# Will this change to a Trainium2 kernel pass its check?

The kernel runs 3 model parts in a row (starcoder3, gmlpb, pe) on the 8 cores of one Trainium2 chip. It is written with Tile and Bass and kept as a source tree under src/, which a build step joins into one file. The check builds it, runs it in the instruction-level simulator with the race detector on, and compares the outputs with a reference. The source before the change passes.

## The change

~~~diff
--- a/src/common/rope.py
+++ b/src/common/rope.py
@@ -1,33 +1,34 @@
 from src.common.banks import half
 from src.common.kit import ALU
-def table(s, raw, loaded, tiles, width, twice, wide, ring, out):
-    dve, pe = s.dve, s.pe
-    i, w = wide.take(dve)
+def tables(s, raws, loaded, tiles, width, twice, wides, ring, outs):
+    dve, pe, act, marks = s.dve, s.pe, s.act, []
     dve.wait(loaded)
-    if twice:
-        parts = [w[:, :, h * width : (h + 1) * width] for h in range(2)]
-    else:
-        v = w.rearrange("p t (h c two) -> p t h c two", h=2, two=2)
-        parts = [v[:, :, h, :, e] for h in range(2) for e in range(2)]
-    for part in parts:
-        mark = dve.mark(dve.e.tensor_copy(part, raw))
-    b, ps = ring.take(pe)
-    pe.wait(mark, s.m["ident"])
-    for t in range(tiles):
-        last = pe.e.transpose(half(ps)[:, t * 128 : (t + 1) * 128], w[:, t], s.c["ident"])
-    done = pe.mark(last)
-    wide.give(i, done)
-    dve.wait(done)
-    mark = dve.mark(dve.e.tensor_copy(out.rearrange("f (p t) -> f t p", t=tiles), half(ps)[:, : tiles * 128].rearrange("f (t p) -> f t p", t=tiles)))
-    ring.give(b, mark)
-    return mark
+    for raw, w in zip(raws, wides):
+        if twice:
+            parts = [w[:, :, h * width : (h + 1) * width] for h in range(2)]
+        else:
+            v = w.rearrange("p t (h c two) -> p t h c two", h=2, two=2)
+            parts = [v[:, :, h, :, e] for h in range(2) for e in range(2)]
+        for part in parts:
+            mark = dve.mark(dve.e.tensor_copy(part, raw))
+        marks.append(mark)
+    for w, out, mark in zip(wides, outs, list(marks)):
+        b, ps = ring.take(pe)
+        pe.wait(mark, s.m["ident"])
+        for t in range(tiles):
+            last = pe.e.transpose(half(ps)[:, t * 128 : (t + 1) * 128], w[:, t], s.c["ident"])
+        act.wait(pe.mark(last))
+        src = half(ps)[:, : tiles * 128].rearrange("f (t p) -> f t p", t=tiles)
+        marks.append(act.mark(act.e.copy(out.rearrange("f (p t) -> f t p", t=tiles), src)))
+        ring.give(b, marks[-1])
+    return marks
 def apply(s, rot, rot_ready, q, ready, cos, sin, tables, out, ring, temps):
     dve, pe, n = s.dve, s.pe, q.shape[1]
     b, ps = ring.take(pe)
     pe.wait(ready, rot_ready)
     turned = pe.mark(pe.e.matmul(ps[:, :n], lhsT=rot, rhs=q, start=True, stop=True))
     i, a = temps[0].take(dve)
-    dve.wait(ready, tables)
+    dve.wait(ready, *tables)
     m1 = dve.mark(dve.e.tensor_tensor(a[:, :n], q, cos, ALU.mult))
     j, c = temps[1].take(dve)
     dve.wait(turned)
--- a/src/pe/mlp.py
+++ b/src/pe/mlp.py
@@ -45,13 +45,12 @@
     bias = (s.c["ones"][96:97, :48], s.rows_c[96:97, :], s.m["ebd"])
     b, ps, mark = fold_halves(s, s.egot[:48], 48, 512, [s.m["egot", 0], s.m["egot", 1]], ring, bias)
     dve.wait(mark, s.m["els_m"], s.m["ex2s"], *s.m["down_over"])
-    halves = [slice(512 * j, 512 * j + 512) for j in range(2)]
-    for j, js in enumerate(halves):
-        marks.append(dve.mark(dve.e.tensor_tensor(s.y2[:, js], ps[64 * j : 64 * j + 48, :], s.elm[:, js], ALU.mult)))
-    ring.give(b, marks[1])
-    for j, js in enumerate(halves):
-        dve.wait(marks[j])
-        marks[j] = dve.mark(dve.e.tensor_tensor(s.y2[:, js], s.y2[:, js], s.ex2s.rearrange("p R f -> p (R f)")[:, js], ALU.add))
     out = s.all2[:, :].rearrange("(i s p) f -> s i p f", s=8, p=16)
+    for j in range(2):
+        js = slice(512 * j, 512 * j + 512)
+        m = dve.mark(dve.e.tensor_tensor(s.y2[:, js], ps[64 * j : 64 * j + 48, :], s.elm[:, js], ALU.mult))
+        dve.wait(m)
+        marks.append(dve.mark(dve.e.tensor_tensor(s.y2[:, js], s.y2[:, js], s.ex2s.rearrange("p R f -> p (R f)")[:, js], ALU.add)))
+    ring.give(b, m)
     s.m["all2"] = s.exchange.to_root("y2", lambda rank: out[rank], s.y2, marks)
 
--- a/src/pe/order.py
+++ b/src/pe/order.py
@@ -29,26 +29,24 @@
             attend.product(s, (u - 5) // 3, mr)
         if 2 <= u < 8:
             attend.turn(s, u - 2, tr)
-        if u in (3, 4):
-            down.own(s, u - 2, 0, 80, B(0), s.act)
-    attend.send(s, [s.m["folded", 1], s.m["folded", 2]])
+    attend.send(s, s.m["part_sent", 1])
     fill(s, 99)
     s.m["down_over"] = [(s.pe, s.pe.n)]
-    down.send_rows(s, 1)
     down.send(s, 4, after=s.m["emixall"])
     for t in range(3):
         out.tile(s, t, B(1, 2))
     out.send_stats(s)
     out.send_x2(s, B(3))
-    down.own(s, 3, 0, 80, B(0), s.act)
-    down.own(s, 4, 0, 80, B(0), s.act)
-    down.send_rows(s, 2)
+    for j in (1, 2, 3):
+        down.own(s, j, 0, 80, B(0, 5), s.act)
+    down.send_rows(s, 1)
     down.send(s, 5, after=s.m["eh2"])
     out.weight_sums(s, B(4))
     mlp.up(s, B(1, 2, 3, 4), lambda: out.statistics(s, [B(6), B(7)]))
     out.send_residual(s)
     mlp.down(s, B(4, 5, 6, 7))
-    down.own(s, 5, 0, 80, B(0), s.act)
-    down.send_rows(s, 3)
+    for j in (4, 5):
+        down.own(s, j, 0, 80, B(0, 5), s.act)
+    down.send_rows(s, 2)
     mlp.own(s, B(1, 2))
 
--- a/src/pe/plan.py
+++ b/src/pe/plan.py
@@ -30,7 +30,7 @@
     s.eraw = [g.take(f"eraw{i}", [128, TILES, 32]) for i in range(2)]
     q = region(s, "G", s.xown_byte, s.xown_byte + 4096)
     r = region(s, "G", s.xown_byte + 8192, s.q_byte)
-    s.ewide = Ring([r.take("ewide0", [128, TILES, 128])])
+    s.ewide = [r.take("ewide0", [128, TILES, 128]), region(s, "A", 17408).take("ewide1", [128, TILES, 128])]
     s.e_rope = [Ring([x.take(f"erope_{n}{i}", [128, T]) for i in range(2)]) for n, x in zip("sab", (q, q, r))]
     s.est, s.egot_st, s.etot = q.take("est", [128, TILES, 2], F32), q.take("egot_st", [128, 8, TILES, 2], F32), q.take("etot", [128, TILES, 2], F32)
     s.etmp = Ring([region(s, "A", 3072 * i).take(f"etmp{i}", [128, 2, T], F32) for i in range(2)])
--- a/src/pe/qkv.py
+++ b/src/pe/qkv.py
@@ -4,8 +4,7 @@
 from src.common.vectors import col
 from src.pe.config import N, SCALE, T, TILES
 def tables(s, ring):
-    for raw, out in zip(s.eraw, (s.ecos, s.esin)):
-        s.m["etables"] = rope.table(s, raw, s.m["etab"], TILES, 32, False, s.ewide, ring, out)
+    s.m["etables"] = rope.tables(s, s.eraw, s.m["etab"], TILES, 32, False, s.ewide, ring, (s.ecos, s.esin))
 def block(s, name, ring):
     pe = s.pe
     i, ps = ring.take(pe)
--- a/src/schedule.py
+++ b/src/schedule.py
@@ -1,7 +1,6 @@
 from contextlib import ExitStack
 from src.common import consts, vectors
 from src.common.banks import Banks
-from src.common.clock import Ring
 from src.common.kit import F32
 from src.common.plan import region
 from src.common.state import State
@@ -35,7 +34,7 @@
     s.eps, s.bq_scaled = g.take("eps", [128, 1], F32), g.take("bq_scaled", [128, 3], F32)
     s.ga, s.ba = g.take("ga", [128, 24]), g.take("ba", [128, 24])
     early = s.early = region(s, "A")
-    s.wide = Ring([early.take(f"wide{i}", [128, 5, 128]) for i in range(2)])
+    s.wide = [early.take(f"wide{i}", [128, 5, 128]) for i in range(2)]
     s.raw_tables = [early.take(n + "_raw", [128, 5, 64]) for n in ("cos", "sin")]
     first.place(s)
     out.place(s)
--- a/src/star/down.py
+++ b/src/star/down.py
@@ -3,15 +3,17 @@
 from src.common.plan import region
 from src.star.config import N, CHUNKS, TILES, D
 GROUPS = ((0, 1), (1, 2), (3, 3))
-ROWS = ((0, 1), (1, 2), (3, 2), (5, 1))
+ROWS = ((0, 1), (1, 3), (4, 2))
 def place(s):
     s.wd = region(s, "B").take("wd", [128, 6, D])
     e = region(s, "E")
     one = e.take("part1", [128, TILES, 1024])
     s.bd80 = region(s, "E").take("bd80", [80, D])
     s.part = [region(s, "E", 10240).take("part0", [128, TILES, 512]), one, e.take("part2", [128, TILES, 1536])]
-    s.got0 = region(s, "G", s.xown_byte).take("got0", [80, 8, 512])
-    s.got = region(s, "D").take("got", [80, 8, 1536])
+    s.got = [region(s, "G", s.xown_byte).take("got0", [80, 8, 512])]
+    s.got += [region(s, "D", 8192 * j).take(f"got{j + 1}", [80, 8, 512]) for j in range(3)]
+    s.got += [region(s, "E").take("got4", [80, 8, 512])]
+    s.got += [region(s, "B", 24576).take("got5", [80, 8, 512])]
     s.y0 = region(s, "C").take("y0", [80, D])
     s.all0 = [s.nc.dram_tensor(f"all0_{r}", [640, 512 * n], s.y0.dtype) for r, (_, n) in enumerate(ROWS)]
 def load(s, after):
@@ -41,23 +43,20 @@
     mark = clock.mark(clock.e.copy(out, ps) if clock is s.act else clock.e.tensor_copy(out, ps))
     ring.give(b, mark)
     s.m.setdefault(("partial", g), {})[j, t] = mark
-def _landing(s, j):
-    at = 512 * ((j - 1) % 3)
-    return s.got[:, :, at : at + 512] if j else s.got0
 def send(s, j, t0=0, n=TILES, after=None):
     g, first = next((i, f) for i, (f, w) in enumerate(GROUPS) if f <= j < f + w)
     at = slice(512 * (j - first), 512 * (j - first) + 512)
     marks = [m for (jj, t), m in s.m["partial", g].items() if jj == j and t0 <= t < t0 + n]
     if (j, t0) == (0, 0):
         marks.append(s.exchange.signal("free", [s.m["residual_sent"], *s.m["h_read"]]))
-    out = _landing(s, j)[16 * t0 : 16 * (t0 + n)]
+    out = s.got[j][16 * t0 : 16 * (t0 + n)]
     mark = s.exchange.scatter(f"dn{j}_{t0}", out, s.part[g][:, t0 : t0 + n, at], "R (S p) i f -> S (i p) R f", [*marks, after])
     s.m.setdefault(("got", j), []).append(mark)
     s.m.setdefault(("part_sent", g), []).append(s.exchange.read)
 def own(s, j, first, last, ring, clock):
     js = slice(j * 512, (j + 1) * 512)
     res = (s.c["ident"][:last, :last], s.x2s.rearrange("p R f -> p (R f)")[:last, js], s.m["x2b"])
-    b, ps, mark = fold(s, _landing(s, j), last, s.m["got", j], ring, [res])
+    b, ps, mark = fold(s, s.got[j], last, s.m["got", j], ring, [res])
     clock.wait(mark)
     out, src = s.y0[first:last, js], ps[first:last]
     done = clock.mark(clock.e.copy(out, src) if clock is s.act else clock.e.tensor_copy(out, src))
--- a/src/star/first.py
+++ b/src/star/first.py
@@ -29,11 +29,13 @@
     s.m["wq"] += [s.stream.load(s.wq[:, k], s.ins[N + "w_q"].rearrange("(p k) n -> p k n", p=128)[:, k])] * 6
 def _load_x(s, t):
     i, slot, free = s.x.open()
-    s.m["x"][t] = (i, slot, s.stream.load(slot, s.ins[N + "x"][t * 128 : (t + 1) * 128, :], free))
+    cuts = (0, D // 2, D) if t == 0 else (0, D)
+    src = s.ins[N + "x"][t * 128 : (t + 1) * 128, :]
+    s.m["x"][t] = (i, slot, [s.stream.load(slot[:, a:b], src[:, a:b], free) for a, b in zip(cuts, cuts[1:])])
 def stats(s, t):
     dve, act, (_, x, loaded), sm = s.dve, s.act, s.m["x"][t], s.ln_small[:, t]
-    dve.wait(loaded)
     for k in range(6):
+        dve.wait(loaded[-1] if k > 2 else loaded[0])
         last = dve.e.bn_stats(sm[:, 6 * k : 6 * k + 6], x[:, k * 512 : (k + 1) * 512])
     dve.wait(dve.mark(last))
     mv = dve.mark(dve.e.bn_aggr(sm[:, 36:38], sm[:, 0:36].rearrange("p (a b) -> p a b", b=6)))
@@ -41,7 +43,7 @@
     s.m["ln_sd", t] = act.mark(act.e.activation(sm[:, 38:39], sm[:, 37:38], ACT.Sqrt, bias=s.eps, scale=1.0))
 def sums_on_act(s, t):
     act, (_, x, loaded), sm = s.act, s.m["x"][t], s.ln_small[:, t]
-    act.wait(loaded)
+    act.wait(*loaded)
     act.wait(act.mark(act.e.activation(s.ln_junk, x, ACT.Copy, accum_out=sm[:, 40:41])))
     s.m["ln_sums"] = act.mark(act.e.activation(s.ln_junk, x, ACT.Square, accum_out=sm[:, 41:42]))
 def stats_from_sums(s, t):
--- a/src/star/order.py
+++ b/src/star/order.py
@@ -43,10 +43,8 @@
             vectors.turn(s, s.turn_ring)
             qkv.scale_bias(s)
         if k == 16:
-            for raw, o in zip(s.raw_tables, (s.cos, s.sin)):
-                s.m["tables"] = rope.table(s, raw, s.m["tables_raw"], 5, 64, True, s.wide, s.turn_ring, o)
+            s.m["tables"] = rope.tables(s, s.raw_tables, s.m["tables_raw"], 5, 64, True, s.wide, s.turn_ring, (s.cos, s.sin))
     out.load(s, s.pid["sp"])
-    up.load(s, 0, 12, [s.m["tables"], s.m["wkv_own"], (s.dve, s.m["xn", 4][1])])
     s.m["rows_gone"] = [(s.dve, s.dve.n), (s.pe, s.pe.n)]
     first.gain(s, 1, 4)
     qkv.send_kv(s, 0, *accs[3], B(3))
@@ -58,7 +56,7 @@
     qkv.send_kv(s, 1, *next(qkv.block(s, 1, None, accs)), accs)
     for part in qkv.block(s, 1, 0, accs):
         pass
-    up.load(s, 12, 24, [s.m["kv_all", 0], s.m["kv_all", 1]])
+    up.load(s, [*s.m["tables"], (s.dve, s.m["xn", 4][1]), s.m["kv_all", 0], s.m["kv_all", 1]])
     qkv.evacuate(s, 1, 0, *part, accs)
     qkv.rotate(s, 1, 0, s.flip_ring)
     qkv.receive_kv(s, 0)
--- a/src/star/up.py
+++ b/src/star/up.py
@@ -6,8 +6,8 @@
     s.wu = region(s, "A").take("wu", [128, 24, 768])
     q = region(s, "G", s.q_byte)
     s.hid = q.take("hid", [128, 6, T])
-def load(s, first, last, after):
-    s.m["wu"] = [*s.m.get("wu", []), *s.stream.slices(s.wu[:, first:last], rows(s.ins[N + "w_up"])[:, first:last], 4, after)]
+def load(s, after):
+    s.m["wu"] = s.stream.slices(s.wu, rows(s.ins[N + "w_up"]), 4, after)
 def block(s, c, m, ring):
     f, n = CHUNKS[c]
     t0, w = f * 128, n * 128
~~~

## Review

The change moves landing tiles, rope tables and the weight load. Which files does src/ hold, so that the placement code can be opened?

~~~text
$ wc -l src/*
    1 src/NAME
  206 src/build.py
   33 src/common/arena.py
   21 src/common/banks.py
   41 src/common/clock.py
   26 src/common/consts.py
   63 src/common/exchange.py
   22 src/common/fold.py
    7 src/common/kit.py
   62 src/common/norm.py
   14 src/common/plan.py
   40 src/common/rope.py
   40 src/common/softmax.py
   19 src/common/state.py
   20 src/common/stream.py
   34 src/common/vectors.py
    2 src/gmlp/config.py
   59 src/gmlp/enter.py
   64 src/gmlp/gate.py
   41 src/gmlp/order.py
   48 src/gmlp/plan.py
   17 src/gmlp/pos.py
   17 src/main.py
   34 src/pe/attend.py
    5 src/pe/config.py
   37 src/pe/enter.py
   56 src/pe/mlp.py
   53 src/pe/order.py
   61 src/pe/out.py
   53 src/pe/plan.py
   41 src/pe/qkv.py
   66 src/schedule.py
   60 src/star/attend.py
    7 src/star/config.py
   71 src/star/down.py
   87 src/star/first.py
   38 src/star/norm2.py
  146 src/star/order.py
   37 src/star/out.py
  101 src/star/qkv.py
   23 src/star/up.py
 1873 total
~~~

The change edits pe/order.py at its folds and sends. What is the whole order of the pe program?

~~~text
$ cat -n src/pe/order.py | sed -n '1,53p'
1	from src.common import consts
2	from src.pe import attend, enter, mlp, out, plan, qkv
3	from src.star import down
4	from src.star.order import fill
5	def run(s):
6	    B = s.banks.ring
7	    consts.build_late(s)
8	    qkv.tables(s, B(1, 2))
9	    fill(s, 3)
10	    enter.own_columns(s, s.pid["pool"])
11	    plan.store_y1(s)
12	    enter.normalise(s, [B(i) for i in (1, 2, 3, 4)])
13	    for j in (1, 2, 3):
14	        down.send(s, j, after=s.m["all1", 0])
15	    big, small = B(1, 2), B(3, 4)
16	    sr, tr, mr = B(6, 7), B(3, 4), B(5)
17	    k, q = qkv.block(s, "w_k", big), qkv.block(s, "w_q", big)
18	    qkv.evacuate(s, "w_k", k, big, small)
19	    v = qkv.block(s, "w_v", big)
20	    qkv.evacuate(s, "w_q", q, big, small)
21	    qkv.evacuate(s, "w_v", v, big, small)
22	    for u in range(9):
23	        if u < 6:
24	            attend.scores(s, u, sr)
25	            attend.soften(s, u, sr)
26	        if u == 1:
27	            qkv.turn_v(s, small)
28	        if u in (5, 8):
29	            attend.product(s, (u - 5) // 3, mr)
30	        if 2 <= u < 8:
31	            attend.turn(s, u - 2, tr)
32	        if u in (3, 4):
33	            down.own(s, u - 2, 0, 80, B(0), s.act)
34	    attend.send(s, [s.m["folded", 1], s.m["folded", 2]])
35	    fill(s, 99)
36	    s.m["down_over"] = [(s.pe, s.pe.n)]
37	    down.send_rows(s, 1)
38	    down.send(s, 4, after=s.m["emixall"])
39	    for t in range(3):
40	        out.tile(s, t, B(1, 2))
41	    out.send_stats(s)
42	    out.send_x2(s, B(3))
43	    down.own(s, 3, 0, 80, B(0), s.act)
44	    down.own(s, 4, 0, 80, B(0), s.act)
45	    down.send_rows(s, 2)
46	    down.send(s, 5, after=s.m["eh2"])
47	    out.weight_sums(s, B(4))
48	    mlp.up(s, B(1, 2, 3, 4), lambda: out.statistics(s, [B(6), B(7)]))
49	    out.send_residual(s)
50	    mlp.down(s, B(4, 5, 6, 7))
51	    down.own(s, 5, 0, 80, B(0), s.act)
52	    down.send_rows(s, 3)
53	    mlp.own(s, B(1, 2))
~~~

The change puts ewide1 in region A at 17408. Which tiles does pe/plan.py place, and at which bytes?

~~~text
$ cat -n src/pe/plan.py | sed -n '1,53p'
1	from src.common import softmax
2	from src.common.clock import Ring
3	from src.common.kit import F32, rows
4	from src.common.plan import region
5	from src.pe.config import N, T, D, TILES
6	def place(s):
7	    f, a, c, b = region(s, "F"), region(s, "A"), region(s, "C", 6144), region(s, "B")
8	    s.ew = {n: f.take("e" + n, [128, k, m]) for n, k, m in (("w_k", 8, 128), ("w_q", 8, 128), ("w_v", 8, 128), ("w_o", 8, 128), ("w_up", 8, 512), ("w_down", 4, D))}
9	    s.all1 = c.take("all1", [128, 4, 512])
10	    s.emixall = c.take("emixall", [128, 8, T])
11	    s.els = c.take("els", [128, 128])
12	    s.ehT, s.eh2, s.ex2s = a.take("ehT", [128, 8, T]), a.take("eh2", [128, 8, T]), a.take("ex2s", [48, 8, 128])
13	    s.eq, s.ek, s.evT = (a.take(n, [128, T]) for n in ("eq", "ek", "evT"))
14	    s.ev = a.take("ev", [128, TILES, 128])
15	    s.exn = Ring([a.take(f"exn{i}", [128, 512]) for i in range(3)])
16	    s.epT = Ring([a.take(f"epT{i}", [128, TILES, T]) for i in range(2)])
17	    s.e_soft = softmax.rings(a, "esm", T)
18	    s.emix, s.ehown = a.take("emix", [128, T]), a.take("ehown", [128, T])
19	    s.ex2, s.exown = a.take("ex2", [128, TILES, 128]), a.take("exown", [128, TILES, 128])
20	    s.ehid = a.take("ehid", [128, 4, T])
21	    s.ehn = Ring([a.take(f"ehn{i}", [128, 128]) for i in range(2)])
22	    s.ejunk = region(s, "F", 24 * 1024 + 1792).take("ejunk", [128, 128])
23	    s.epart, s.egot, s.y2 = b.take("epart", [128, TILES, D]), b.take("egot", [128, 8, D]), b.take("y2", [48, D])
24	    s.elm = region(s, "E", 28672).take("elm", [48, D])
25	    s.ebo = region(s, "F", 24 * 1024 + 1536).take("ebo", [1, 128])
26	    s.all2 = s.nc.dram_tensor("all2", [T, D], s.y2.dtype)
27	    s.out1 = s.nc.dram_tensor("out1", [512, 512], s.y2.dtype)
28	    g = region(s, "G", 2304, 4864)
29	    s.ecos, s.esin = g.take("ecos", [128, T]), g.take("esin", [128, T])
30	    s.eraw = [g.take(f"eraw{i}", [128, TILES, 32]) for i in range(2)]
31	    q = region(s, "G", s.xown_byte, s.xown_byte + 4096)
32	    r = region(s, "G", s.xown_byte + 8192, s.q_byte)
33	    s.ewide = Ring([r.take("ewide0", [128, TILES, 128])])
34	    s.e_rope = [Ring([x.take(f"erope_{n}{i}", [128, T]) for i in range(2)]) for n, x in zip("sab", (q, q, r))]
35	    s.est, s.egot_st, s.etot = q.take("est", [128, TILES, 2], F32), q.take("egot_st", [128, 8, TILES, 2], F32), q.take("etot", [128, TILES, 2], F32)
36	    s.etmp = Ring([region(s, "A", 3072 * i).take(f"etmp{i}", [128, 2, T], F32) for i in range(2)])
37	    s.espread = region(s, "A", 17408).take("espread", [128, 2, T], F32)
38	    s.egb, s.egw, s.evals = q.take("egb", [128, 8, 2]), q.take("egw", [128, 4, 2], F32), q.take("evals", [128, TILES, 2], F32)
39	    s.ehilo, s.erows = q.take("ehilo", [128, TILES, 2, 2]), region(s, "A", 14336).take("erows", [2, 2, T])
40	    s.esmall, s.eln = q.take("esmall", [128, 4, TILES], F32), q.take("eln", [128, TILES, 8], F32)
41	def load_early(s, after):
42	    st, ins = s.stream, s.ins
43	    s.m["etab"] = [st.load(r, ins[N + n].rearrange("(p t) w -> p t w", p=128), after) for n, r in zip(("cos", "sin"), s.eraw)]
44	    s.m["ebo"] = st.load(s.ebo, ins[N + "b_o"].unsqueeze(0))
45	    s.m["ebd"] = st.load(s.rows_c[96:97, :], ins[N + "b_down"].unsqueeze(0))
46	def load(s, names, after):
47	    s.sp.wait(after)
48	    for n in names:
49	        s.m["e", n] = s.stream.slices(s.ew[n], rows(s.ins[N + n]), 8)
50	def load_scale(s, out, name, after):
51	    s.m["e" + name] = s.stream.load(out, s.ins[N + name].partition_broadcast(out.shape[0]), [after])
52	def store_y1(s):
53	    s.m["out1"] = s.stream.load(s.out1[:, :].rearrange("(i p) f -> p i f", p=128), s.all1, [s.m["all1", 0], s.m["all1", 3]])
~~~

ewide1 in region A may meet the gmlp tiles. Which tiles does gmlp/plan.py place, and at which bytes?

~~~text
$ cat -n src/gmlp/plan.py | sed -n '1,48p'
1	from src.common.kit import BF, F32, rows
2	from src.common.plan import region
3	from src.gmlp.config import N
4	def place(s):
5	    f, c, a = region(s, "F"), region(s, "C", 6144), region(s, "A")
6	    s.win = [f.take("win0", [128, 4, 3072]), a.take("win1", [128, 4, 3072])]
7	    s.wout = [c.take("wout0", [128, 12, 512]), a.take("wout1", [128, 12, 512])]
8	    d = region(s, "D")
9	    s.wpos_raw = d.take("wpos_raw", [128, 4, 512])
10	    old = region(s, "G", s.xown_byte)
11	    s.posT = [old.take(f"posT{b}", [128, 4, 512]) for b in (0, 1)]
12	    s.gX = d.take("gX", [64, 512], F32)
13	    s.gxn, s.ghT = d.take("gxn", [64, 512]), d.take("ghT", [128, 4, 64])
14	    s.uv = d.take("uv", [128, 1536])
15	    s.sv, s.mixed = d.take("sv", [128, 4, 192]), d.take("mixed", [128, 4, 192])
16	    s.gate, s.gpT = d.take("gate", [64, 8, 192]), d.take("gpT", [128, 12, 64])
17	    s.gs = [d.take(f"gs{b}", [128, 192]) for b in (0, 1)]
18	    s.bs = [d.take(f"bs{b}", [128, 192]) for b in (0, 1)]
19	    s.rows_a, s.rows_c = d.take("rows_a", [128, 1024]), region(s, "D", 28672).take("rows_c", [128, 1024])
20	    s.y1 = region(s, "D", 27648).take("y1", [64, 512])
21	    s.gsm, s.gtmp = d.take("gsm", [128, 48], F32), d.take("gtmp", [64, 512], F32)
22	    s.bin_rows, s.bout_rows = [s.rows_a, s.rows_c], [s.rows_a[96:97, :512], s.rows_a[96:97, 512:]]
23	def load_first(s, after):
24	    st, ins = s.stream, s.ins
25	    s.m["win", 0] = st.slices(s.win[0], rows(ins[N + "w_in0"]), 1, after)
26	    s.m["wout", 0] = st.slices(s.wout[0], rows(ins[N + "w_out0"]), 6)
27	def _rows(s, out, b):
28	    return [s.stream.load(out[32 * i : 32 * i + 1, :], b[i * 1024 : (i + 1) * 1024].unsqueeze(0)) for i in range(3)]
29	def load_second(s, up_over, quiet):
30	    st, ins = s.stream, s.ins
31	    s.sp.wait(*up_over)
32	    s.m["bin", 0] = _rows(s, s.rows_a, ins[N + "b_in0"])
33	    s.sp.wait(*quiet)
34	    s.m["wpos", 0] = st.load(s.wpos_raw, rows(ins[N + "w_pos0"]))
35	    s.m["bout"] = [st.load(s.bout_rows[b], ins[N + f"b_out{b}"].unsqueeze(0)) for b in (0, 1)]
36	    s.m["gsbs"] = []
37	    for b in (0, 1):
38	        s.m["gsbs"] += [st.load(s.gs[b], ins[N + f"g_s{b}"].partition_broadcast(128)), st.load(s.bs[b], ins[N + f"b_s{b}"].partition_broadcast(128))]
39	    load_win1(s, (0, 1), None)
40	def load_win1(s, ks, after):
41	    s.sp.wait(after)
42	    w = rows(s.ins[N + "w_in1"])
43	    for k in ks:
44	        s.m.setdefault(("win", 1), []).append(s.stream.load(s.win[1][:, k : k + 1], w[:, k : k + 1]))
45	def load_rest1(s):
46	    s.m["bin", 1] = _rows(s, s.rows_c, s.ins[N + "b_in1"])
47	    s.m["wpos", 1] = s.stream.load(s.wpos_raw, rows(s.ins[N + "w_pos1"]), s.m["pos_turned", 0])
48	    s.m["wout", 1] = s.stream.slices(s.wout[1], rows(s.ins[N + "w_out1"]), 6)
~~~

These lines put ewide1 on A 17408 to 18176, under win1 slice k=2 and exn0. Open hazards: ewide1 against win1 and exn0. How do rings and waits in clock.py work?

~~~text
$ cat -n src/common/clock.py | sed -n '1,41p'
1	class Count:
2	    def __init__(self, tc, name):
3	        self.name, self.sem, self.n = name, tc.alloc_semaphore(name), 0
4	    def add(self, ins, by=1):
5	        ins.then_inc(self.sem, by)
6	        return self.expect(by)
7	    def expect(self, by):
8	        self.n += by
9	        return (self, self.n)
10	class Clock(Count):
11	    def __init__(self, tc, engine, name):
12	        super().__init__(tc, name)
13	        self.e, self.seen = engine, {}
14	    def wait(self, *marks):
15	        for mark in marks:
16	            if mark is None:
17	                continue
18	            if isinstance(mark, list):
19	                self.wait(*mark)
20	                continue
21	            count, n = mark
22	            if self.seen.get(count.name, 0) < n:
23	                self.e.wait_ge(count.sem, n)
24	                self.seen[count.name] = n
25	    def mark(self, ins):
26	        return self.add(ins)
27	class Ring:
28	    def __init__(self, slots):
29	        self.slots, self.credit, self.n = slots, [[] for _ in slots], 0
30	    def take(self, clock):
31	        i, slot, marks = self.open()
32	        clock.wait(*marks)
33	        return i, slot
34	    def open(self):
35	        i = self.n % len(self.slots)
36	        self.n += 1
37	        marks, self.credit[i] = self.credit[i], None
38	        assert marks is not None, "the slot's last readers come later in the program"
39	        return i, self.slots[i], marks
40	    def give(self, i, *marks):
41	        self.credit[i] = [*(self.credit[i] or []), *marks]
~~~

The list of 41 files names gmlp/order.py, which runs just before the pe program and reads win1. Where do the gmlp steps that read win1 stand, and when are its slices 2 and 3 loaded?

~~~text
$ cat -n src/gmlp/order.py | sed -n '1,41p'
1	from src.gmlp import enter, gate, plan, pos
2	from src.pe import plan as eplan
3	from src.star import down
4	from src.star.order import fill
5	def run(s):
6	    ring, big = s.banks.ring(1, 2), s.banks.ring(3, 4)
7	    x, ready = s.y0[:64, :512], list(s.m["y0", 0])
8	    for b in (0, 1):
9	        enter.norm_in(s, b, x, ready)
10	        fill(s, 2)
11	        if b == 0:
12	            down.own(s, 0, 64, 80, s.down_ring, s.act)
13	        enter.turn(s, b, ring)
14	        enter.project(s, b, big)
15	        if b == 0:
16	            win0_over = (s.pe, s.pe.n)
17	        pos.turn(s, b, ring, s.act)
18	        enter.send_side(s, b)
19	        if b == 0:
20	            plan.load_win1(s, (2,), s.m["sv"])
21	        else:
22	            eplan.load(s, ("w_o",), s.m["sv"])
23	        fill(s, 4 if b else 3)
24	        gate.mix(s, b, big)
25	        if b == 0:
26	            plan.load_win1(s, (3,), s.m["gate"])
27	            plan.load_rest1(s)
28	        fill(s, 2)
29	        out = (s.gX, s.y1)[b]
30	        ready = [gate.leave(s, b, ring, x, out)]
31	        if b == 0:
32	            down.send_rows(s, 0)
33	            s.sp.wait(win0_over, (s.pe, s.pe.n))
34	            eplan.load(s, ("w_k", "w_q"), None)
35	        x = out
36	    eplan.load(s, ("w_v",), s.m["gate"])
37	    gate.send(s, ready[0])
38	    eplan.load(s, ("w_up", "w_down"), s.m["all1", 0])
39	    eplan.load_scale(s, s.els, "ls_a", None)
40	    eplan.load_scale(s, s.elm, "ls_m", None)
41	    s.m["block1_over"] = [(s.pe, s.pe.n), (s.dve, s.dve.n), (s.act, s.act.n)]
~~~

ewide1 shares bytes with the exn ring, whose writers no printed line shows. Which engine writes exn in pe/enter.py, and what does it wait for before doing so?

~~~text
$ cat -n src/pe/enter.py | sed -n '1,37p'
1	from src.common import norm
2	from src.common.banks import half
3	from src.common.kit import ALU, ACT
4	from src.common.vectors import col
5	from src.pe.config import N, TILES
6	def own_columns(s, pid):
7	    from_ = s.all1[:, 0:TILES, s.ds((pid % 4) * 128, 128)]
8	    s.pool.wait(s.m["all1", 0], s.m["block1_over"])
9	    s.m["exown"] = s.pool.mark(s.pool.e.tensor_copy(s.exown, from_))
10	def normalise(s, rings):
11	    dve, pe, act = s.dve, s.pe, s.act
12	    dve.wait(s.m["all1", 0], s.m["block1_over"])
13	    for t in range(TILES):
14	        last = dve.e.bn_stats(s.eln[:, t, 0:6], s.all1[:, t])
15	    dve.wait(dve.mark(last))
16	    for t in range(TILES):
17	        last = dve.e.bn_aggr(s.eln[:, t, 6:8], s.eln[:, t, 0:6])
18	    norm.rsqrt(s, s.eln[:, :, 7], s.esmall[:, 0], s.esmall[:, 1], s.esmall[:, 2], [dve.mark(last)])
19	    banks = [r.take(pe) for r in rings]
20	    for t in range(TILES):
21	        slot, xn = s.exn.take(dve)
22	        mark = dve.mark(dve.e.tensor_scalar(xn, s.all1[:, t], s.eln[:, t, 6:7], s.esmall[:, 0, t : t + 1], ALU.subtract, ALU.mult))
23	        pe.wait(mark)
24	        for k in range(4):
25	            last = pe.e.transpose(half(banks[k][1])[:, t * 128 : (t + 1) * 128], xn[:, k * 128 : (k + 1) * 128], s.c["ident"])
26	        done = pe.mark(last)
27	        s.exn.give(slot, done)
28	    act.wait(s.m["block1_over"])
29	    s.m["ehT"] = [None] * 8
30	    for k in range(4):
31	        e = dve if k % 2 else act
32	        e.wait(done)
33	        for kk in (k, k + 4):
34	            out, src, g, b = s.ehT[:, kk], half(banks[k][1])[:, :384], col(s, N + "g_a", kk), col(s, N + "b_a", kk)
35	            ins = act.e.activation(out, src, ACT.Identity, bias=b, scale=g) if e is act else dve.e.tensor_scalar(out, src, g, b, ALU.mult, ALU.add)
36	            s.m["ehT"][kk] = e.mark(ins)
37	        rings[k].give(banks[k][0], s.m["ehT"][k + 4])
~~~

ewide1 overlaps win1, so the readers of win1 decide that hazard, and gmlp/enter.py is listed with 59 lines. Which engine reads win1, and which engine waits on that reading afterwards?

~~~text
$ cat -n src/gmlp/enter.py | sed -n '1,59p'
1	from src.common import norm
2	from src.common.banks import half
3	from src.common.kit import ALU, ACT
4	from src.common.vectors import col
5	from src.gmlp.config import N, P
6	def norm_in(s, b, x, ready):
7	    dve, sm = s.dve, s.gsm
8	    dve.wait(*ready)
9	    dve.wait(dve.mark(dve.e.bn_stats(sm[:P, 0:6], x)))
10	    dve.wait(dve.mark(dve.e.bn_aggr(sm[:P, 6:8], sm[:P, 0:6])))
11	    norm.rsqrt1(s, sm[:P, 7:8], sm[:P, 8:9], sm[:P, 9:10], sm[:P, 10:12])
12	    s.m["gxn"] = dve.mark(dve.e.tensor_scalar(s.gxn, x, sm[:P, 6:7], sm[:P, 8:9], ALU.subtract, ALU.mult))
13	def turn(s, b, ring):
14	    pe, marks = s.pe, []
15	    for clock, ks in ((s.dve, (0, 1)), (s.act, (2, 3))):
16	        i, ps = ring.take(pe)
17	        pe.wait(s.m["gxn"])
18	        for k in ks:
19	            last = pe.e.transpose(half(ps)[:, k * 64 : (k + 1) * 64], s.gxn[:, k * 128 : (k + 1) * 128], s.c["ident"][:P, :P])
20	        done = pe.mark(last)
21	        clock.wait(done)
22	        for k in ks:
23	            out, src, g, c = s.ghT[:, k], half(ps)[:, k * 64 : (k + 1) * 64], col(s, N + f"g_a{b}", k), col(s, N + f"b_a{b}", k)
24	            ins = clock.e.activation(out, src, ACT.Identity, bias=c, scale=g) if clock is s.act else clock.e.tensor_scalar(out, src, g, c, ALU.mult, ALU.add)
25	            mark = clock.mark(ins)
26	        ring.give(i, mark)
27	        marks.append(mark)
28	    s.m["ghT"] = marks
29	def project(s, b, ring):
30	    pe, act, dve, sm = s.pe, s.act, s.dve, s.gsm
31	    rows, ones = s.bin_rows[b], s.c["ones"]
32	    for j in range(3):
33	        i, ps = ring.take(pe)
34	        pe.wait(s.m["ghT"], s.m["win", b], s.m["bin", b])
35	        for k in range(4):
36	            for h in (0, 1):
37	                c = h * 1536 + j * 512
38	                pe.e.matmul(ps[64 * h : 64 * h + 64, :], lhsT=s.ghT[:, k], rhs=s.win[b][:, k, c : c + 512], start=k == 0, stop=False)
39	        for h in (0, 1):
40	            c = h * 3 + j
41	            r = slice(32 * (c // 2), 32 * (c // 2) + 1)
42	            last = pe.e.matmul(ps[64 * h : 64 * h + 64, :], lhsT=ones[r, :P], rhs=rows[r, 512 * (c % 2) : 512 * (c % 2) + 512], start=False, stop=True)
43	        done = pe.mark(last)
44	        act.wait(done, *s.m.get("uv_free", []))
45	        g = act.mark(act.e.activation(s.uv[:, j * 512 : (j + 1) * 512], ps, ACT.Gelu_apprx_tanh))
46	        ring.give(i, g)
47	        dve.wait(g)
48	        last = dve.mark(dve.e.bn_stats(sm[64:, 12 + 6 * j : 18 + 6 * j], s.uv[64:, j * 512 : (j + 1) * 512]))
49	    s.m["gelu"] = g
50	    s.m["vstats"] = last
51	def send_side(s, b):
52	    dve, sm = s.dve, s.gsm
53	    dve.wait(s.m["vstats"])
54	    dve.wait(dve.mark(dve.e.bn_aggr(sm[64:, 6:8], sm[64:, 12:30].rearrange("p (a b) -> p a b", b=6))))
55	    norm.rsqrt1(s, sm[64:, 7:8], sm[64:, 8:9], sm[64:, 9:10], sm[64:, 10:12])
56	    v = s.uv[64:, :]
57	    done = dve.mark(dve.e.tensor_scalar(v, v, sm[64:, 6:7], sm[64:, 8:9], ALU.subtract, ALU.mult))
58	    s.m["sv"] = s.exchange.scatter(f"sv{b}", s.sv, v, "R (i p) (S f) -> S (R p) i f", [done], p=16)
59	    s.m["v_sent"] = s.exchange.read
~~~

By its name, gmlp/gate.py likely holds the last steps of gmlp before qkv.tables. What does DVE wait for there, so that its later write of ewide1 follows the reads of win1?

~~~text
$ cat -n src/gmlp/gate.py | sed -n '1,64p'
1	from src.common.banks import half
2	from src.common.kit import ALU, ACT
3	from src.common.vectors import col
4	from src.gmlp.config import N, P
5	def mix(s, b, ring):
6	    dve, pe, act = s.dve, s.pe, s.act
7	    full = [128, 4, 192]
8	    dve.wait(s.m["sv"], *s.m["gsbs"])
9	    dve.wait(dve.mark(dve.e.tensor_tensor(s.sv, s.sv, s.gs[b].unsqueeze(1).to_broadcast(full), ALU.mult)))
10	    ready = dve.mark(dve.e.tensor_tensor(s.sv, s.sv, s.bs[b].unsqueeze(1).to_broadcast(full), ALU.add))
11	    pe.wait(ready, *s.m["posT", b])
12	    marks = []
13	    for two in range(2):
14	        i, ps = ring.take(pe)
15	        for p in (2 * two, 2 * two + 1):
16	            o = ps[:, 192 * (p % 2) : 192 * (p % 2) + 192]
17	            for r in range(4):
18	                last = pe.e.matmul(o, lhsT=s.posT[b][:, r, p * 128 : (p + 1) * 128], rhs=s.sv[:, r], start=r == 0, stop=r == 3)
19	        done = pe.mark(last)
20	        clock = dve if two else act
21	        clock.wait(done, *s.m.get("mixed_free", []))
22	        for p in (2 * two, 2 * two + 1):
23	            o, bias = ps[:, 192 * (p % 2) : 192 * (p % 2) + 192], col(s, N + f"b_pos{b}", p)
24	            if clock is act:
25	                mark = act.mark(act.e.activation(s.mixed[:, p], o, ACT.Identity, bias=bias, scale=1.0))
26	            else:
27	                mark = dve.mark(dve.e.tensor_scalar(s.mixed[:, p], o, bias, None, ALU.add))
28	        ring.give(i, mark)
29	        marks.append(mark)
30	    s.m["gate"] = s.exchange.scatter(f"gate{b}", s.gate, s.mixed, "R (S p) i f -> S (i p) R f", marks)
31	    s.m["mixed_free"] = [s.exchange.read]
32	def leave(s, b, ring, x, out):
33	    dve, pe, act = s.dve, s.pe, s.act
34	    u, gate, thirds = s.uv[:P, :], s.gate.rearrange("p R f -> p (R f)"), []
35	    dve.wait(s.m["gate"], s.m["gelu"])
36	    for j in range(3):
37	        c = slice(512 * j, 512 * j + 512)
38	        mark = dve.mark(dve.e.tensor_tensor(u[:, c], u[:, c], gate[:, c], ALU.mult))
39	        i, ps = ring.take(pe)
40	        pe.wait(mark)
41	        for k in range(4):
42	            last = pe.e.transpose(half(ps)[:, k * 64 : (k + 1) * 64], u[:, (4 * j + k) * 128 : (4 * j + k + 1) * 128], s.c["ident"][:P, :P])
43	        done = pe.mark(last)
44	        act.wait(done)
45	        thirds.append(act.mark(act.e.copy(s.gpT[:, 4 * j : 4 * j + 4], half(ps)[:, :256].rearrange("p (k t) -> p k t", k=4))))
46	        ring.give(i, thirds[-1])
47	    s.m["uv_free"] = [done, s.m["v_sent"]]
48	    i, ps = ring.take(pe)
49	    pe.wait(s.m["wout", b], s.m["bout"])
50	    pe.e.matmul(ps[:P, :], lhsT=s.c["ones"][96:97, :P], rhs=s.bout_rows[b], start=True, stop=False)
51	    for k in range(12):
52	        pe.wait(thirds[k // 4])
53	        o = ps[64 * (k % 2) : 64 * (k % 2) + 64, :]
54	        last = pe.e.matmul(o, lhsT=s.gpT[:, k], rhs=s.wout[b][:, k], start=k == 1, stop=k >= 10)
55	    done = pe.mark(last)
56	    dve.wait(done)
57	    dve.wait(dve.mark(dve.e.tensor_tensor(s.gtmp, ps[:P, :], x, ALU.add)))
58	    mark = dve.mark(dve.e.tensor_tensor(out, s.gtmp, ps[P:, :], ALU.add))
59	    ring.give(i, mark)
60	    return mark
61	def send(s, ready):
62	    for first, n in ((0, 3), (3, 1)):
63	        out, in_ = s.all1[:, first : first + n], s.y1[16 * first : 16 * (first + n)]
64	        s.m["all1", first] = s.exchange.gather(f"y1_{first}", out, in_, "R (i p) f -> S (R p) i f", [ready], p=16)
~~~

gmlp/gate.py lines 55 to 58 have DVE wait for PE after win1. Open: the exn0 write at pe/enter.py line 22, with no wait seen before it for PE's ewide1 transposes. Does norm.rsqrt make DVE wait for another engine?

~~~text
$ cat -n src/common/norm.py | sed -n '1,62p'
1	from src.common.kit import BF, F32, I32, ALU, AX, EPS
2	SEED, C0, C1 = float(0x5F1FFFF9), 1.68191391, 0.703952253
3	def rsqrt(s, v, y, t, w, ready=()):
4	    d = s.dve
5	    d.wait(*ready)
6	    chain = lambda ins: d.wait(d.mark(ins))
7	    chain(d.e.tensor_scalar(v, v, EPS, None, ALU.add))
8	    chain(d.e.tensor_scalar(t.bitcast(I32), v.bitcast(I32), 1, None, ALU.logical_shift_right))
9	    chain(d.e.tensor_scalar(y.bitcast(I32), t.bitcast(I32), -1.0, SEED, ALU.mult, ALU.add))
10	    for c0, c1 in ((C0, C1), (1.5, 0.5)):
11	        chain(d.e.tensor_tensor(t, y, y, ALU.mult))
12	        chain(d.e.scalar_tensor_tensor(t, v, -c1, t, ALU.mult, ALU.mult))
13	        chain(d.e.scalar_tensor_tensor(y, t, c0, y, ALU.add, ALU.mult))
14	def rsqrt1(s, v, y, t, w, sign=1.0):
15	    d = s.dve
16	    chain = lambda ins: d.wait(d.mark(ins))
17	    d.e.tensor_scalar(w[:, 0:1], v, -C1 * sign, -C1 * EPS, ALU.mult, ALU.add)
18	    d.e.tensor_scalar(w[:, 1:2], v, -0.5 * sign, -0.5 * EPS, ALU.mult, ALU.add)
19	    chain(d.e.tensor_scalar(v, v, sign, EPS, ALU.mult, ALU.add))
20	    chain(d.e.tensor_scalar(t.bitcast(I32), v.bitcast(I32), 1, None, ALU.logical_shift_right))
21	    chain(d.e.tensor_scalar(y.bitcast(I32), t.bitcast(I32), -1.0, SEED, ALU.mult, ALU.add))
22	    for i, c0 in enumerate((C0, 1.5)):
23	        chain(d.e.tensor_scalar(t, y, y, w[:, i : i + 1], ALU.mult, ALU.mult))
24	        chain(d.e.scalar_tensor_tensor(y, t, c0, y, ALU.add, ALU.mult))
25	def finish1(s, got, c, width, arrived):
26	    d = s.dve
27	    d.wait(arrived)
28	    chain = lambda ins: d.wait(d.mark(ins))
29	    chain(d.e.tensor_reduce(c[:, 0:2], got.rearrange("p R t -> p t R"), AX.X, ALU.add))
30	    chain(d.e.tensor_scalar(c[:, 0:2], c[:, 0:2], 1.0 / width, None, ALU.mult))
31	    chain(d.e.scalar_tensor_tensor(c[:, 2:3], c[:, 0:1], c[:, 0:1], c[:, 1:2], ALU.mult, ALU.subtract))
32	    rsqrt1(s, c[:, 2:3], c[:, 3:4], c[:, 4:5], c[:, 5:7], -1.0)
33	def finish(s, got, tot, small, n, width, arrived):
34	    d = s.dve
35	    d.wait(arrived)
36	    d.wait(d.mark(d.e.tensor_reduce(tot, got.rearrange("p R i t -> p i t R"), AX.X, ALU.add)))
37	    d.wait(d.mark(d.e.tensor_scalar(tot, tot, 1.0 / width, None, ALU.mult)))
38	    var, y, t, w = (small[:, i, :n] for i in range(4))
39	    d.wait(d.mark(d.e.tensor_tensor(t, tot[:, :, 0], tot[:, :, 0], ALU.mult)))
40	    m = d.mark(d.e.tensor_tensor(var, tot[:, :, 1], t, ALU.subtract))
41	    rsqrt(s, var, y, t, w, [m])
42	def spread(s, vals, hilo, rows, out, rings):
43	    dve, pe, act, tiles = s.dve, s.pe, s.act, vals.shape[1]
44	    dve.wait(dve.mark(dve.e.tensor_copy(hilo[:, :, :, 0], vals)))
45	    split = dve.mark(dve.e.tensor_tensor(hilo[:, :, :, 1], vals, hilo[:, :, :, 0], ALU.subtract))
46	    marks, n = [split, split], tiles * 128
47	    def evacuate(j, last, dst, src, b):
48	        clock = (dve, act)[j]
49	        clock.wait(pe.mark(last))
50	        marks[j] = clock.mark(clock.e.tensor_copy(dst, src) if clock is dve else clock.e.copy(dst, src))
51	        rings[j].give(b, marks[j])
52	    for j in range(2):
53	        b, ps = rings[j].take(pe)
54	        pe.wait(split)
55	        for t in range(tiles):
56	            last = pe.e.matmul(ps[:2, t * 128 : (t + 1) * 128], lhsT=hilo[:, t, j], rhs=s.c["ident"], start=True, stop=True)
57	        evacuate(j, last, rows[:, j], ps[:2, :n], b)
58	    for j in range(2):
59	        b, ps = rings[j].take(pe)
60	        pe.wait(marks[j])
61	        evacuate(j, pe.e.matmul(ps[:, :n], lhsT=s.c["ones"][:2, :], rhs=rows[:, j], start=True, stop=True), out[:, j], ps[:, :n], b)
62	    return marks
~~~

norm.rsqrt, lines 3 to 13, runs on DVE alone, so it adds no PE wait before the exn0 write. Does Region.take in common/arena.py align or pad, so that exn0 really starts at A byte 17408?

~~~text
$ cat -n src/common/arena.py | sed -n '1,33p'
1	from src.common.kit import BF, F32, KB
2	SBUF_BYTES = 206 * KB
3	WIDTH = {BF: 2, F32: 4}
4	class Arena:
5	    def __init__(self, nc, stack):
6	        self.nc, self.placed, self.names = nc, [], set()
7	        self.start = (nc.sbuf_base + 31) // 32 * 32
8	        self.slab = stack.enter_context(nc.sbuf_tensor("slab", [128, SBUF_BYTES // 2], BF))
9	        assert nc.sbuf_base >= self.start + SBUF_BYTES
10	        self.banks = [stack.enter_context(nc.psum_tensor(f"bank{i}", [128, 512], F32)) for i in range(8)]
11	    def at(self, name, byte, shape, dtype=BF):
12	        n = WIDTH[dtype]
13	        for s in shape[1:]:
14	            n *= s
15	        assert byte % 32 == 0 and byte + n <= SBUF_BYTES, (name, byte, n)
16	        assert name not in self.names, name
17	        self.names.add(name)
18	        t = self.nc.alloc_sbuf_tensor_at(name, list(shape), dtype, offset=self.start + byte)
19	        self.placed.append(t)
20	        return t[tuple(slice(None) for _ in shape)]
21	class Region:
22	    def __init__(self, arena, first, last):
23	        self.arena, self.first, self.last, self.at_ = arena, first, last, first
24	    def take(self, name, shape, dtype=BF):
25	        n = WIDTH[dtype]
26	        for s in shape[1:]:
27	            n *= s
28	        t = self.arena.at(name, self.at_, shape, dtype)
29	        self.at_ += (n + 31) // 32 * 32
30	        assert self.at_ <= self.last, (name, self.at_, self.last)
31	        return t
32	    def reset(self):
33	        self.at_ = self.first
~~~

The exn0 offset is a sum over T and TILES of the pe program, which no printed line gives as numbers, and within normalise DVE's only foreign marks before exn0 are all1 and block1_over. Where are T, D, TILES set and where is block1_over or etables set or used?

~~~text
$ grep -rnE 'block1_over|etables|"tables"|^ *(N, )?.*\b(T|D|TILES)\b.* = .*[0-9]|folded' src
src/pe/config.py:2:T, D, TILES = 384, 1024, 3
src/pe/order.py:34:    attend.send(s, [s.m["folded", 1], s.m["folded", 2]])
src/pe/enter.py:8:    s.pool.wait(s.m["all1", 0], s.m["block1_over"])
src/pe/enter.py:12:    dve.wait(s.m["all1", 0], s.m["block1_over"])
src/pe/enter.py:28:    act.wait(s.m["block1_over"])
src/pe/qkv.py:8:        s.m["etables"] = rope.table(s, raw, s.m["etab"], TILES, 32, False, s.ewide, ring, out)
src/pe/qkv.py:30:    done = rope.apply(s, s.c["rot_pair"], s.m["rot_pair"], q, mark, s.ecos, s.esin, s.m["etables"], out, rot_ring, s.e_rope[1:])
src/gmlp/pos.py:12:        clock.wait(done, s.m["residual_sent"], s.m["h_read"], s.m["folded", 0])
src/gmlp/config.py:2:P, D, GATE, OWN = 64, 512, 1536, 192
src/gmlp/order.py:41:    s.m["block1_over"] = [(s.pe, s.pe.n), (s.dve, s.dve.n), (s.act, s.act.n)]
src/star/down.py:65:    s.m["folded", j] = mark
src/star/config.py:2:T, D = 640, 3072
src/star/config.py:3:TILES = 5
src/star/order.py:47:                s.m["tables"] = rope.table(s, raw, s.m["tables_raw"], 5, 64, True, s.wide, s.turn_ring, o)
src/star/order.py:49:    up.load(s, 0, 12, [s.m["tables"], s.m["wkv_own"], (s.dve, s.m["xn", 4][1])])
src/star/qkv.py:83:    turned = rope.apply(s, s.c["rot_half"], s.m["rot_half"], q[:, :n], mark, s.cos[:, t0 : t0 + n], s.sin[:, t0 : t0 + n], s.m["tables"], out, ring, [s.rope_a, s.rope_b])
~~~

arena.py packs by 32 bytes and pe/config.py line 2 gives T 384 and TILES 3, so exn0 starts at 17408 as ewide1 does. The exn0 write stays without a wait for PE's ewide1 transposes. Does the check report the exn0 write in pe/enter.py line 22 against the ewide1 transposes?

## Verdict

1. rope.tables moves the evacuation from DVE to ACT. Before, DVE waited for the PE transposes (dve.wait(done)) inside rope.table. Now ACT waits and DVE goes on after its copies.
2. pe/plan.py adds ewide1 at A 17408, 3 x 128 x 2 = 768 bytes. Its ring is gone. exn0 starts at 6144 + 6144 + 2048 + 3 x 768 + 768 = 17408 in A, so the bytes are shared.
3. Deciding hazard: in pe/enter.py line 12 DVE waits for all1 and block1_over. block1_over is taken in gmlp/order.py line 41, before the tables, and all1's gathers wait for the y1 mark made before them. norm.rsqrt is DVE alone, and the first exn take has no credit. Line 22 then writes exn0 with nothing ordering it after PE's transposes of ewide1. It should fire, likely as a race report.
4. ewide1 against win1: gate.py lines 55 to 58 put DVE behind the later PE matmuls; closed.

Forecast: data race.

## The check

~~~text
tile_stack_starcoder3_gmlpb_pe.py: 39 modules, 1702 lines
E   concourse.bass_interp.WorkerRaceCondition: Worker process crashed during simulation: 1 (exit code 1), 2 (exit code 1), 4 (exit code 1), 5 (exit code 1), 6 (exit code 1), 7 (exit code 1), 8 (exit code 1)
E   Worker 1 raised bass_rust.RaceCondition: Single-core race (core 0)
E   WRITE(timed_kernel/exn0_249) without proper synchronization with prior op READ(timed_kernel/ewide1_282) which is PE instruction #1240, but this WRITE is only synchronized with PE instructions through #1236.
E   Prior Instruction I-22102 :  PE Matmult wait:S[dve]>=281 out=[dt.bfloat16@bank2_set:[[1024, 128], [1, 128]]] in=[dt.bfloat16@timed_kernel/ident_102_set:[[128, 128], [1, 128]], dt.bfloat16@timed_kernel/ewide1_282_set:[[384, 128], [1, 128]]] start_tensor_calc=True stop_tensor_calc=True is_transpose=True tile_size=(128, 128) tile_position=(0, 0)  layer=timed_kernel
E   Current Instruction I-22169 : DVE TensorScalarPtr wait:S[dve]>=292 out=[dt.bfloat16@timed_kernel/exn0_249_set:[[512, 128], [1, 512]]] in=[dt.bfloat16@timed_kernel/all1_239_set:[[2048, 128], [1, 512]], dt.float32@timed_kernel/eln_301_set+6:[[24, 128], [1, 1]], dt.float32@timed_kernel/esmall_300_set:[[12, 128], [1, 1]]] op0=AluOpType.subtract reverse0=False op1=AluOpType.mult reverse1=False apply_transpose=False is_tensor_scalar_addr=False is_scalar_tensor_tensor=False is_tensor_tensor_scan=False negate_second_output=False  update:S[dve]++1 layer=timed_kernel
E   Prior READ AP: PhysicalAccessPattern(ap=[[384, 128], [1, 128]], offset=0, dtype=dt.bfloat16, dynamic_ap_info=None, memref='timed_kernel/ewide1_282', memsetref='timed_kernel/ewide1_282_set', shape_register=None, bass_ap=None)
E   Current WRITE AP: PhysicalAccessPattern(ap=[[512, 128], [1, 512]], offset=0, dtype=dt.bfloat16, dynamic_ap_info=None, memref='timed_kernel/exn0_249', memsetref='timed_kernel/exn0_249_set', shape_register=None, bass_ap=None)
E   Shadow view of prior READ:1220
E   Shadow view of current WRITE:1783
E   Prior Instruction Traceback:
E     File "test_sim_stack_starcoder3_gmlpb_pe.py", line 1161, in test_tile_stack_starcoder3_gmlpb_pe
E       _rtest()
E     File "test_sim_stack_starcoder3_gmlpb_pe.py", line 867, in test_tile_stack_starcoder3_gmlpb_pe
E       _ret = tile_stack_starcoder3_gmlpb_pe_kernel(tc, ins, outs)
E     File "src/main.py:17, in tile_stack_starcoder3_gmlpb_pe_kernel
E       schedule__run(tc, {k: whole(v) for k, v in ins.items()}, [whole(o) for o in outs])
E     File "src/schedule.py:25, in schedule__run
E       pe_order__run(s)
E     File "src/pe/order.py:8, in pe_order__run
E       pe_qkv__tables(s, B(1, 2))
E     File "src/pe/qkv.py:7, in pe_qkv__tables
E       s.m["etables"] = common_rope__tables(s, s.eraw, s.m["etab"], pe_config__TILES, 32, False, s.ewide, ring, (s.ecos, s.esin))
E     File "src/common/rope.py:19, in common_rope__tables
E       last = pe.e.transpose(common_banks__half(ps)[:, t * 128 : (t + 1) * 128], w[:, t], s.c["ident"])
E   Current Instruction Traceback:
E     File "test_sim_stack_starcoder3_gmlpb_pe.py", line 1161, in test_tile_stack_starcoder3_gmlpb_pe
E       _rtest()
E     File "test_sim_stack_starcoder3_gmlpb_pe.py", line 867, in test_tile_stack_starcoder3_gmlpb_pe
E       _ret = tile_stack_starcoder3_gmlpb_pe_kernel(tc, ins, outs)
E     File "src/main.py:17, in tile_stack_starcoder3_gmlpb_pe_kernel
E       schedule__run(tc, {k: whole(v) for k, v in ins.items()}, [whole(o) for o in outs])
E     File "src/schedule.py:25, in schedule__run
E       pe_order__run(s)
E     File "src/pe/order.py:12, in pe_order__run
E       pe_enter__normalise(s, [B(i) for i in (1, 2, 3, 4)])
E     File "src/pe/enter.py:22, in pe_enter__normalise
E       mark = dve.mark(dve.e.tensor_scalar(xn, s.all1[:, t], s.eln[:, t, 6:7], s.esmall[:, 0, t : t + 1], common_kit__ALU.subtract, common_kit__ALU.mult))
E   caused by RuntimeError: in instruction I-22169: OpDebugInfo(OpDebugInfoData { op_name: None, tensorizer_id: None, filename: Some("tile_stack_starcoder3_gmlpb_pe.py"), lineno: Some(1392), bass_funcname: Some("pe_enter__normalise"), kernel_name: Some("test_tile_stack_starcoder3_gmlpb_pe:timed_kernel"), 
E   (The other workers' errors are in this exception's `raised`, and on stderr.)
1 failed
~~~

## Finding the cause

The output answers yes: the exn0 write raced with the ewide1 read of PE instruction 1240, DVE being synchronised through 1236. Which lines of src/ use rows_gone or place tiles in regions B, D and E?

~~~text
$ grep -rnE 'rows_gone|region\(s, "[BDE]"|ewide|etables' src
src/pe/plan.py:7:    f, a, c, b = region(s, "F"), region(s, "A"), region(s, "C", 6144), region(s, "B")
src/pe/plan.py:24:    s.elm = region(s, "E", 28672).take("elm", [48, D])
src/pe/plan.py:33:    s.ewide = [r.take("ewide0", [128, TILES, 128]), region(s, "A", 17408).take("ewide1", [128, TILES, 128])]
src/pe/qkv.py:7:    s.m["etables"] = rope.tables(s, s.eraw, s.m["etab"], TILES, 32, False, s.ewide, ring, (s.ecos, s.esin))
src/pe/qkv.py:29:    done = rope.apply(s, s.c["rot_pair"], s.m["rot_pair"], q, mark, s.ecos, s.esin, s.m["etables"], out, rot_ring, s.e_rope[1:])
src/gmlp/plan.py:8:    d = region(s, "D")
src/gmlp/plan.py:19:    s.rows_a, s.rows_c = d.take("rows_a", [128, 1024]), region(s, "D", 28672).take("rows_c", [128, 1024])
src/gmlp/plan.py:20:    s.y1 = region(s, "D", 27648).take("y1", [64, 512])
src/star/down.py:8:    s.wd = region(s, "B").take("wd", [128, 6, D])
src/star/down.py:9:    e = region(s, "E")
src/star/down.py:11:    s.bd80 = region(s, "E").take("bd80", [80, D])
src/star/down.py:12:    s.part = [region(s, "E", 10240).take("part0", [128, TILES, 512]), one, e.take("part2", [128, TILES, 1536])]
src/star/down.py:14:    s.got += [region(s, "D", 8192 * j).take(f"got{j + 1}", [80, 8, 512]) for j in range(3)]
src/star/down.py:15:    s.got += [region(s, "E").take("got4", [80, 8, 512])]
src/star/down.py:16:    s.got += [region(s, "B", 24576).take("got5", [80, 8, 512])]
src/star/first.py:7:    f, b, d = region(s, "F"), region(s, "B"), region(s, "D")
src/star/first.py:12:    s.ln_junk = region(s, "D", 18432).take("ln_junk", [128, D])
src/star/norm2.py:15:    s.h2 = region(s, "D").take("h2", [128, TILES, 8, 3, 128])
src/star/order.py:48:    s.m["rows_gone"] = [(s.dve, s.dve.n), (s.pe, s.pe.n)]
src/star/attend.py:11:    e = region(s, "E")
src/star/attend.py:33:            e.wait(s.m["rows_gone"])
src/star/qkv.py:15:    c = region(s, "B", 18432)
~~~

A wait in enter.py after rsqrt could stand before the line that takes the banks. Where in src/ does enter.py take its banks and call rsqrt?

~~~text
$ grep -rnE 'banks = |norm\.rsqrt\(|exn' src
src/pe/plan.py:15:    s.exn = Ring([a.take(f"exn{i}", [128, 512]) for i in range(3)])
src/pe/enter.py:18:    norm.rsqrt(s, s.eln[:, :, 7], s.esmall[:, 0], s.esmall[:, 1], s.esmall[:, 2], [dve.mark(last)])
src/pe/enter.py:19:    banks = [r.take(pe) for r in rings]
src/pe/enter.py:21:        slot, xn = s.exn.take(dve)
src/pe/enter.py:27:        s.exn.give(slot, done)
src/schedule.py:16:        s.banks = Banks(s.arena)
src/common/arena.py:10:        self.banks = [stack.enter_context(nc.psum_tensor(f"bank{i}", [128, 512], F32)) for i in range(8)]
~~~

The greps showed enter.py line 19 as the one line that takes the banks, after rsqrt at line 18, and etables set at pe/qkv.py line 7, before normalise at pe/order.py line 12. Does a DVE wait for etables at line 19 order the exn0 write behind the ewide1 transposes?

The message names the DVE write of exn0 at src/pe/enter.py line 22 and an earlier PE read of ewide1 by the transpose at src/common/rope.py line 19, PE instruction 1240, while DVE is synchronised with PE only through 1236. The change to src/pe/plan.py line 33 places ewide1 at A byte 17408, where exn0 also starts. In the old rope.table DVE evacuated the PSUM bank itself and so waited for the transposes; in rope.tables ACT does that, and DVE runs on. Line 12 of enter.py waits for all1 and block1_over, both fixed before the tables. The marks of etables end with ACT's copies, each behind its PE transposes, so a DVE wait for them before the exn loop restores the order after the statistics chain.

~~~diff
--- a/src/pe/enter.py
+++ b/src/pe/enter.py
@@ -16,6 +16,7 @@
     for t in range(TILES):
         last = dve.e.bn_aggr(s.eln[:, t, 6:8], s.eln[:, t, 0:6])
     norm.rsqrt(s, s.eln[:, :, 7], s.esmall[:, 0], s.esmall[:, 1], s.esmall[:, 2], [dve.mark(last)])
+    dve.wait(s.m["etables"])
     banks = [r.take(pe) for r in rings]
     for t in range(TILES):
         slot, xn = s.exn.take(dve)
~~~

The kernel likely passes: DVE reaches the exn0 write only after ACT has copied both tables, so the reported race is gone, and the ewide1 bytes stay shared. The wait stands after the statistics and rsqrt, so it likely costs little, and ACT's copies need nothing that DVE issues later.

~~~text
tile_stack_starcoder3_gmlpb_pe.py: 39 modules, 1703 lines
Relative error of output 0 in the simulator: 5.228e-03
Relative error of output 1 in the simulator: 7.730e-03
Relative error of output 2 in the simulator: 8.410e-03
1 passed
~~~

## Why

The change places ewide1 at byte 17408 of region A (src/pe/plan.py), where exn0 also starts, and moves the PSUM evacuation in src/common/rope.py from DVE to ACT, so DVE no longer waits there for PE's transposes. In src/pe/enter.py DVE then wrote exn0 while synchronised with PE only through instruction 1236, though PE instruction 1240 read ewide1; worker 1 raised RaceCondition on that pair. With a DVE wait for etables before the exn loop the check passed, the bytes still shared. The runs did not try the placement or the move to ACT alone. In these runs the exn0 write over ewide1 failed with no wait leading back to PE's transposes of it and held behind ACT's copies that follow them; the earlier source had no ewide1.

Read before the verdict: src/pe/order.py:1-53, src/pe/plan.py:1-53, src/gmlp/plan.py:1-48, src/common/clock.py:1-41, src/gmlp/order.py:1-41, src/pe/enter.py:1-37, src/gmlp/enter.py:1-59, src/gmlp/gate.py:1-64, src/common/norm.py:1-62, src/common/arena.py:1-33.
